# Will this change to a Trainium2 kernel pass its check?

The kernel runs 3 model parts in a row (granite350, mixerl, yuan) on the 8 cores of one Trainium2 chip. It is written with Tile and Bass and kept as a source tree under src/, which a build step joins into one file. The check builds it, runs it in the instruction-level simulator with the race detector on, and compares the outputs with a reference. The source before the change passes.

## The change

~~~diff
--- a/src/order.py
+++ b/src/order.py
@@ -8,16 +8,16 @@
     ("peak", 4, 0), ("weights", 3), ("squares", 6), ("peak", 4, 1), ("split", 5), ("rturn", 1), ("peak", 4, 2), ("resid", 2), ("peak", 4, 3),
     ("squares", 7), ("scales", 6), ("norm", 3), ("project", 6), ("rturn", 2), ("row", 4), ("mix", 3), ("gate", 0), ("peak", 5, 0), ("weights", 4),
     ("send", 3), ("hturn", 0), ("scales", 7), ("peak", 5, 1), ("norm", 4), ("turn", 7), ("down", 0), ("peak", 5, 2), ("split", 6), ("mix", 4),
-    ("gate", 1), ("send", 4), ("peak", 5, 3), ("project", 7), ("hturn", 1), ("row", 5), ("gate", 2), ("peak", 6, 0), ("split", 7), ("down", 1),
-    ("peak", 6, 1), ("hturn", 2), ("peak", 6, 2), ("clear", 1), ("fold", 0), ("down", 2), ("peak", 6, 3), ("weights", 5), ("norm", 5), ("clear", 2),
+    ("gate", 1), ("peak", 5, 3), ("project", 7), ("hturn", 1), ("row", 5), ("gate", 2), ("peak", 6, 0), ("split", 7), ("down", 1), ("peak", 6, 1),
+    ("send", 4), ("hturn", 2), ("peak", 6, 2), ("clear", 1), ("fold", 0), ("down", 2), ("peak", 6, 3), ("weights", 5), ("norm", 5), ("clear", 2),
     ("clear", 3), ("add", 0), ("fold", 1), ("row", 6), ("resid", 3), ("peak", 7, 0), ("mstat", 0, 0), ("rturn", 3), ("add", 1), ("peak", 7, 1),
     ("resid", 4), ("mix", 5), ("peak", 7, 2), ("add", 2), ("mstat", 0, 1), ("mstat", 0, 2), ("peak", 7, 3), ("fold", 2), ("rturn", 4), ("row", 7),
     ("mvec",), ("gate", 3), ("send", 5), ("weights", 6), ("mcenter", 0), ("mscale", 0), ("norm", 6), ("fold", 3), ("hturn", 3), ("mup",), ("down", 3),
     ("mix", 6), ("mdn",), ("mstat", 1, 1), ("mstat", 1, 0), ("resid", 5), ("mstat", 1, 2), ("gate", 4), ("send", 6), ("fold", 4), ("rturn", 5),
-    ("mcenter", 1), ("weights", 7), ("mscale", 1), ("hturn", 4), ("mout",), ("fold", 5), ("norm", 7), ("down", 4), ("add", 3), ("mix", 7),
+    ("mcenter", 1), ("idle", 5), ("weights", 7), ("mscale", 1), ("hturn", 4), ("mout",), ("fold", 5), ("norm", 7), ("down", 4), ("idle", 4), ("add", 3), ("mix", 7),
     ("gate", 5), ("resid", 6), ("fold", 6), ("rturn", 6), ("hturn", 5), ("fold", 7), ("mcup", 2), ("mcup", 3), ("mcup", 0), ("send", 7), ("add", 4),
-    ("mcup", 1), ("mcdn", 0), ("mcdn", 1), ("resid", 7), ("mcdn", 2), ("mbias",), ("madd", 0), ("rturn", 7), ("gate", 6), ("madd", 1), ("mhand", 0),
-    ("mhand", 1), ("home", 0), ("down", 5), ("hturn", 6), ("madd", 2), ("down", 6), ("gate", 7), ("hturn", 7), ("yscale", 1), ("down", 7),
+    ("mcup", 1), ("mcdn", 0), ("mcdn", 1), ("resid", 7), ("mcdn", 2), ("mbias",), ("idle", 14), ("madd", 0), ("rturn", 7), ("gate", 6), ("madd", 1), ("mhand", 0),
+    ("mhand", 1), ("home", 0), ("down", 5), ("hturn", 6), ("madd", 2), ("down", 6), ("idle", 8), ("gate", 7), ("hturn", 7), ("yscale", 1), ("down", 7),
     ("yscale", 0), ("home", 1), ("ygate", 0, 0), ("add", 5), ("yhid", 0, 0), ("ygate", 0, 1), ("yhid", 0, 1), ("add", 6), ("yturn", 0), ("add", 7),
     ("home", 2), ("show", 0), ("ydn", 0, 0), ("ydn", 0, 1), ("show", 1), ("ygate", 1, 1), ("yhid", 1, 1), ("ygate", 1, 0), ("yhid", 1, 0),
     ("show", 2), ("yadd", 0, 0), ("yturn", 1), ("yadd", 0, 1), ("ydn", 1, 0), ("ydn", 1, 1), ("yadd", 1, 0), ("show", 3), ("yadd", 1, 1), ("show", 4),
~~~

## Review

The diff moves ("send", 4) from before ("peak", 5, 3) to after ("peak", 6, 1) in src/order.py and adds four ("idle", n) steps. This look, which follows from the word idle in the diff, is to find which lines of src/ define an idle step and what reads the order list.

~~~text
$ grep -rnE 'idle|order\b|ORDER|getattr|"send"|def send' src
src/outputs.py:6:def send(k, g, at, left):
src/schedule.py:1:from src import order, outputs
src/schedule.py:7:    "consts": consts.emit, "idle": group.idle, "clear": consts.clear, "prepare": prepare.fold, "others": prepare.others, "squares": scales.squares, "scales": scales.scales, "turn": front.turn, "project": front.project, "split": front.split,
src/schedule.py:8:    "peak": attend.peak, "row": attend.row, "weights": attend.weights, "norm": attend.norm, "mix": attend.mix, "send": output.send_mix,
src/schedule.py:22:    for what, *args in order.ORDER:
src/common/home.py:6:def send(k, sends):
src/common/pe.py:14:def idle(k, n, at, left):
src/common/pe.py:15:    left["idle"] = n
src/common/pe.py:18:    for _ in range(left.pop("idle", 0)):
src/order.py:1:ORDER = [
src/order.py:2:    ("consts",), ("squares", 0), ("scales", 0), ("prepare",), ("idle", 8), ("turn", 0), ("squares", 1), ("idle", 10), ("turn", 1), ("project", 0), ("scales", 1), ("squares", 2),
src/order.py:5:    ("scales", 4), ("mix", 0), ("peak", 2, 0), ("turn", 4), ("weights", 1), ("send", 0), ("squares", 5), ("norm", 1), ("peak", 2, 1), ("mix", 1),
src/order.py:6:    ("split", 3), ("send", 1), ("scales", 5), ("row", 2), ("project", 4), ("weights", 2), ("turn", 5), ("norm", 2), ("peak", 3, 0), ("mix", 2),
src/order.py:7:    ("split", 4), ("resid", 0), ("peak", 3, 1), ("project", 5), ("row", 3), ("clear", 0), ("send", 2), ("rturn", 0), ("resid", 1), ("turn", 6),
src/order.py:10:    ("send", 3), ("hturn", 0), ("scales", 7), ("peak", 5, 1), ("norm", 4), ("turn", 7), ("down", 0), ("peak", 5, 2), ("split", 6), ("mix", 4),
src/order.py:11:    ("gate", 1), ("send", 4), ("peak", 5, 3), ("project", 7), ("hturn", 1), ("row", 5), ("gate", 2), ("peak", 6, 0), ("split", 7), ("down", 1),
src/order.py:15:    ("mvec",), ("gate", 3), ("send", 5), ("weights", 6), ("mcenter", 0), ("mscale", 0), ("norm", 6), ("fold", 3), ("hturn", 3), ("mup",), ("down", 3),
src/order.py:16:    ("mix", 6), ("mdn",), ("mstat", 1, 1), ("mstat", 1, 0), ("resid", 5), ("mstat", 1, 2), ("gate", 4), ("send", 6), ("fold", 4), ("rturn", 5),
src/order.py:18:    ("gate", 5), ("resid", 6), ("fold", 6), ("rturn", 6), ("hturn", 5), ("fold", 7), ("mcup", 2), ("mcup", 3), ("mcup", 0), ("send", 7), ("add", 4),
src/granite350/output.py:5:def send_mix(k, t, at, left):
src/build.py:6:module's names by string (globals(), getattr on a module), assignments to another module's names.
src/build.py:52:            if ours and (n not in self.tree.body or getattr(n, "level", 0)):
src/build.py:85:        at = f"{path_of(self.name)}:{getattr(n, 'lineno', 0)}"
src/build.py:116:            outer = [*a.defaults, *filter(None, a.kw_defaults), *getattr(n, "decorator_list", ())]
src/build.py:117:            outer += [x for x in (*(y.annotation for y in args), getattr(n, "returns", None)) if x]
src/build.py:179:    order, begun = [], set()
src/build.py:185:            if x not in begun and (x in m.strong or not any(needs(x, y, set()) for y in begun - set(order))):
src/build.py:187:        order.append(name)
src/build.py:193:    for name in order:
src/build.py:202:    print(f"{target.name}: {len(order)} modules, {len(out)} lines")
~~~

The grep showed that src/schedule.py:22 walks order.ORDER, that "idle" is defined at src/common/pe.py:14, with a loop at line 18 that pops left["idle"], and that "send" is output.send_mix in src/granite350/output.py:5. This look, from the definition of idle, is to find what idle leaves in left and what the loop at line 18 emits.

~~~text
$ cat -n src/common/pe.py | sed -n '1,60p'
1	def product(nc, out, pairs):
2	    for i, (lhs, rhs) in enumerate(pairs):
3	        last = nc.tensor.matmul(out, lhsT=lhs, rhs=rhs, start=i == 0, stop=i == len(pairs) - 1)
4	    return last
5	def turn(nc, out, blocks, ident):
6	    at = 0
7	    for b in blocks:
8	        rows, cols = b.shape
9	        last = nc.tensor.transpose(out[0:cols, at : at + rows], b, ident[0:rows, 0:rows])
10	        at += rows
11	    return last
12	def total(nc, out, parts, ident):
13	    return product(nc, out, [(ident[:], parts[:, r]) for r in range(8)])
14	def idle(k, n, at, left):
15	    left["idle"] = n
16	    return at
17	def fill(k, bank, left):
18	    for _ in range(left.pop("idle", 0)):
19	        k.nc.tensor.matmul(k.banks[bank][:], lhsT=k.t.blank[:, 0:128], rhs=k.t.blank[:], start=True, stop=True)
~~~

The grep placed send_mix at src/granite350/output.py:5. This look, from that entry, is to find which tiles, queues and semaphores send_mix and its neighbours in the file touch.

~~~text
$ cat -n src/granite350/output.py | sed -n '1,60p'
1	from src.common import columns, exchange, pe as group
2	from src.common.arena import GATE
3	from src.common.isa import A, BF, F, P
4	from src.granite350.config import RESIDUAL, SLOTS, TILES
5	def send_mix(k, t, at, left):
6	    nc, m, s = k.nc, k.t, t % SLOTS
7	    nc.gpsimd.wait_ge(*left["mix", t])
8	    if t >= SLOTS:
9	        nc.gpsimd.wait_ge(k.mix_ok[s], exchange.CREDIT * (t // SLOTS))
10	    exchange.gather(k, m.g_mixg[:, s], m.g_mix[:, t], k.mix_in[s])
11	    return at
12	def residual(k, t, at, left):
13	    nc, m, s = k.nc, k.t, t % SLOTS
14	    pe, act, dve, pool = at
15	    b = k.banks[GATE[0]][:, 0:P]
16	    nc.tensor.wait_ge(*left["bank", GATE[0]])
17	    group.fill(k, GATE[0], left)
18	    nc.tensor.wait_ge(k.load["w_o"], 16)
19	    nc.tensor.wait_ge(k.mix_in[s], exchange.PIECE * (t // SLOTS + 1))
20	    group.product(nc, b, [(m.g_mixg[:, s, r], m.g_wo[:, r]) for r in range(8)]).then_inc(k.pe, 1)
21	    nc.vector.wait_ge(k.load["xs"], 16)
22	    nc.vector.wait_ge(k.pe, pe + 1)
23	    nc.vector.scalar_tensor_tensor(out=m.g_x1n[:, t], in0=b, scalar=RESIDUAL, in1=m.g_xs[:, t], op0=A.mult, op1=A.add).then_inc(k.dve, 1)
24	    nc.vector.wait_ge(k.dve, dve + 1)
25	    nc.vector.tensor_copy(m.g_x1b[:, t % 2], m.g_x1n[:, t]).then_inc(k.dve, 1)
26	    nc.scalar.wait_ge(k.dve, dve + 1)
27	    stat = m.g_x1[:, t, 64:65]
28	    nc.scalar.activation(out=m.g_junk1[:, t], in_=m.g_x1n[:, t], func=F.Square, scale=2.0**-4, accum_out=stat).then_inc(k.act, 1)
29	    left["bank", GATE[0]] = (k.dve, dve + 1)
30	    left["x1", t], left["mix read", t] = (k.dve, dve + 2), (k.pe, pe + 1)
31	    return pe + 1, act + 1, dve + 2, pool
32	def turn(k, t, at, left):
33	    nc, m, s = k.nc, k.t, t % SLOTS
34	    pe, act, dve, pool = at
35	    b = k.banks[GATE[1]][:].bitcast(BF)[:, 0:P]
36	    nc.tensor.wait_ge(*left["bank", GATE[1]])
37	    group.fill(k, GATE[1], left)
38	    nc.tensor.wait_ge(*left["x1", t])
39	    group.turn(nc, b, [m.g_x1b[:, t % 2]], m.ident).then_inc(k.pe, 1)
40	    nc.scalar.wait_ge(*left["columns"])
41	    nc.scalar.wait_ge(k.pe, pe + 1)
42	    nc.scalar.activation(out=m.g_x1[:, t, 0:64].bitcast(BF), in_=b, func=F.Copy, scale=columns.col(k, "g_m")).then_inc(k.act, 1)
43	    left["bank", GATE[1]] = (k.act, act + 1)
44	    nc.gpsimd.wait_ge(k.act, act + 1)
45	    if t >= SLOTS:
46	        nc.gpsimd.wait_ge(k.x1_ok[s], exchange.CREDIT * (t // SLOTS))
47	    exchange.gather(k, m.g_x1g[:, s], m.g_x1[:, t], k.x1_in[s])
48	    if t + SLOTS < TILES:
49	        nc.gpsimd.wait_ge(*left["mix read", t])
50	        exchange.credit(k, k.mix_ok[s])
51	    return pe + 1, act + 1, dve, pool
~~~

The grep showed the loop over order.ORDER at src/schedule.py:22. This look, from that line, is to find how the steps are called, what left carries between them and which module serves each step name.

~~~text
$ cat -n src/schedule.py | sed -n '1,60p'
1	from src import order, outputs
2	from src.common import consts, pe as group, stream
3	from src.granite350 import attend, ffn, finish as granite_finish, front, output, plan as granite_plan, prepare, scales
4	from src.mixerl import channels, finish as mixer_finish, norm, plan as mixer_plan, prepare as mixer_prepare, tokens
5	from src.yuan import down, fold, gate, plan as yuan_plan
6	STEPS = {
7	    "consts": consts.emit, "idle": group.idle, "clear": consts.clear, "prepare": prepare.fold, "others": prepare.others, "squares": scales.squares, "scales": scales.scales, "turn": front.turn, "project": front.project, "split": front.split,
8	    "peak": attend.peak, "row": attend.row, "weights": attend.weights, "norm": attend.norm, "mix": attend.mix, "send": output.send_mix,
9	    "resid": output.residual, "rturn": output.turn, "gate": ffn.gate, "hturn": ffn.turn, "down": ffn.down, "add": granite_finish.add, "home": outputs.send, "show": outputs.show,
10	    "mvec": mixer_prepare.spread, "mstat": norm.stats, "mcenter": norm.center, "mscale": norm.scale, "mup": tokens.up, "mdn": tokens.down,
11	    "mout": channels.hand_out, "mbias": channels.add_bias, "mcup": channels.up, "mcdn": channels.down, "madd": mixer_finish.add,
12	    "mhand": mixer_finish.hand_over,
13	    "fold": fold.fold, "yscale": gate.scales, "ygate": gate.gate, "yhid": gate.hidden, "yturn": gate.turn, "ydn": down.down, "yadd": down.add,
14	}
15	def run(k):
16	    for load in granite_plan.loads(k):
17	        stream.issue(k, load)
18	    stream.trickle(k, mixer_plan.loads(k) + yuan_plan.loads(k), 500)
19	    left = {("bank", b): (k.pe, 0) for b in range(8)}
20	    left["junk"], left["rotation"] = (k.act, 0), (k.dve, 0)
21	    at = (0, 0, 0, 0)
22	    for what, *args in order.ORDER:
23	        at = STEPS[what](k, *args, at, left)
~~~

The lines showed that idle only stores left["idle"], that fill emits matmuls into the bank it is given, that run keeps bank tokens in left, and that send_mix waits on mix_ok[s]. From the mapping of gate, hturn and down to ffn at src/schedule.py:9, which gpsimd waits, gathers and credits now come before send 4?

~~~text
$ cat -n src/granite350/ffn.py | sed -n '1,60p'
1	from src.common import exchange, parts, pe as group, rms, swiglu
2	from src.common.arena import GATE
3	from src.common.isa import BF, P
4	from src.granite350.config import EPS, HIDDEN, SLOTS, TILES
5	def gate(k, t, at, left):
6	    nc, m, s = k.nc, k.t, t % SLOTS
7	    pe = at[0]
8	    g, u = (k.banks[b][:, 0:HIDDEN] for b in GATE)
9	    landed = (k.x1_in[s], exchange.PIECE * (t // SLOTS + 1))
10	    half_r, scale = m.g_hr[:, t : t + 1], m.g_cc[:, t : t + 1]
11	    at = rms.gate_scales(k, at, m.g_x1g[:, s, :, 64:65].rearrange("p r o -> p (r o)"), half_r, scale, EPS, landed)
12	    x = [m.g_x1g[:, s, r, 0:64].bitcast(BF) for r in range(8)]
13	    nc.tensor.wait_ge(*left["bank", GATE[0]])
14	    group.fill(k, GATE[0], left)
15	    nc.tensor.wait_ge(k.load["w_gu"], 32)
16	    nc.tensor.wait_ge(*landed)
17	    for b, bank, c in ((g, GATE[0], 0), (u, GATE[1], HIDDEN)):
18	        nc.tensor.wait_ge(*left["bank", bank])
19	        group.product(nc, b, [(x[r], m.g_wgu[:, r, c : c + HIDDEN]) for r in range(8)]).then_inc(k.pe, 1)
20	    at = swiglu.activate(k, (pe + 2, *at[1:]), g, u, half_r, scale, m.g_th[:], m.g_tmp[:], m.g_hid[:], (at[3] - 1, at[3], pe + 1, pe + 2))
21	    left["hidden", t] = (k.dve, at[2])
22	    left["bank", GATE[0]] = left["bank", GATE[1]] = (k.dve, at[2])
23	    left["x1 read", t] = (k.pe, pe + 2)
24	    return at
25	def turn(k, t, at, left):
26	    nc, m = k.nc, k.t
27	    pe, act, dve, pool = at
28	    b = k.banks[GATE[0]][:].bitcast(BF)[:, 0:HIDDEN]
29	    nc.tensor.wait_ge(*left["bank", GATE[0]])
30	    group.fill(k, GATE[0], left)
31	    nc.tensor.wait_ge(*left["hidden", t])
32	    group.turn(nc, b, [m.g_hid[:, j * P : j * P + P] for j in range(2)], m.ident).then_inc(k.pe, 1)
33	    nc.scalar.wait_ge(k.pe, pe + 1)
34	    nc.scalar.copy(m.g_hidt[:].rearrange("p j n -> p (j n)"), b).then_inc(k.act, 1)
35	    left["turned", t] = left["bank", GATE[0]] = (k.act, act + 1)
36	    return pe + 1, act + 1, dve, pool
37	def down(k, t, at, left):
38	    nc, m, s = k.nc, k.t, t % SLOTS
39	    pe, act, dve, pool = at
40	    nc.tensor.wait_ge(k.load["w_d"], 16)
41	    nc.tensor.wait_ge(*left["turned", t])
42	    banks = GATE[1], GATE[0]
43	    for half, b in enumerate(banks):
44	        nc.tensor.wait_ge(*left["bank", b])
45	        group.product(nc, k.banks[b][:], [(m.g_hidt[:, j], m.g_wd[:, j, half * 512 : half * 512 + 512]) for j in range(2)]).then_inc(k.pe, 1)
46	    at = parts.spread(k, parts.GRANITE[t], (pe + 2, act, dve, pool), banks, left)
47	    if t + SLOTS < TILES:
48	        nc.gpsimd.wait_ge(*left["x1 read", t])
49	        exchange.credit(k, k.x1_ok[s])
50	    return at
~~~

In ffn.py, down waits on x1 read and credits x1_ok at lines 48 and 49, and both gate and hturn fill GATE[0] after waiting on its bank token. From fill at src/common/pe.py:17, which steps call fill, who sets the bank tokens, and what are blank, SLOTS, PIECE, CREDIT and GATE?

~~~text
$ grep -rnE 'fill\(|left\["bank"|blank|SLOTS *=|TILES *=|PIECE *=|CREDIT *=|GATE *=|\bGATE,|PIECE,|left\["mix"|left\["bank read|mix_ok|_ok\b' src
src/common/parts.py:9:        nc.vector.wait_ge(k.parts_ok[s], exchange.CREDIT * (q // SLOTS))
src/common/parts.py:10:        nc.scalar.wait_ge(k.parts_ok[s], exchange.CREDIT * (q // SLOTS))
src/common/parts.py:15:    left["bank", banks[0]], left["bank", banks[1]] = (k.dve, dve + 1), (k.act, act + 1)
src/common/parts.py:22:    nc.tensor.wait_ge(*left["bank", bank])
src/common/parts.py:23:    group.fill(k, bank, left)
src/common/parts.py:31:        exchange.credit(k, k.parts_ok[q % SLOTS])
src/common/kit.py:11:        setattr(k, name + "_ok", [nc.alloc_semaphore(f"{name}_ok{s}") for s in range(3)])
src/common/arena.py:5:    "onesb": ((128,), BF), "negb": ((128,), BF), "half": ((8,), F32), "blank": ((512,), BF), "rows": ((128,), BF), "cols": ((28,), F32),
src/common/arena.py:39:FRONT, PEAKS, WEIGHTS, MIXED, GATE = (0, 1), 2, (3, 4), 5, (6, 7)
src/common/consts.py:7:    nc.gpsimd.memset(t.blank[:], 0.0).then_inc(k.pool, 1)
src/common/exchange.py:1:PIECE, CREDIT = 16, 16
src/common/pe.py:17:def fill(k, bank, left):
src/common/pe.py:19:        k.nc.tensor.matmul(k.banks[bank][:], lhsT=k.t.blank[:, 0:128], rhs=k.t.blank[:], start=True, stop=True)
src/granite350/config.py:2:TILES = TOKENS // 128
src/granite350/config.py:7:SLOTS = 3
src/granite350/output.py:7:    nc.gpsimd.wait_ge(*left["mix", t])
src/granite350/output.py:9:        nc.gpsimd.wait_ge(k.mix_ok[s], exchange.CREDIT * (t // SLOTS))
src/granite350/output.py:16:    nc.tensor.wait_ge(*left["bank", GATE[0]])
src/granite350/output.py:17:    group.fill(k, GATE[0], left)
src/granite350/output.py:29:    left["bank", GATE[0]] = (k.dve, dve + 1)
src/granite350/output.py:36:    nc.tensor.wait_ge(*left["bank", GATE[1]])
src/granite350/output.py:37:    group.fill(k, GATE[1], left)
src/granite350/output.py:43:    left["bank", GATE[1]] = (k.act, act + 1)
src/granite350/output.py:46:        nc.gpsimd.wait_ge(k.x1_ok[s], exchange.CREDIT * (t // SLOTS))
src/granite350/output.py:50:        exchange.credit(k, k.mix_ok[s])
src/granite350/front.py:10:    nc.tensor.wait_ge(*left["bank", bank])
src/granite350/front.py:11:    group.fill(k, bank, left)
src/granite350/front.py:17:        left["x turned", t] = left["bank", bank] = (k.dve, dve + 1)
src/granite350/front.py:21:    left["x turned", t] = left["bank", bank] = (k.act, act + 1)
src/granite350/front.py:60:    left["qk", t] = left["bank", FRONT[t % 2]] = (k.act, act + 2)
src/granite350/finish.py:10:    left["y0", t] = left["bank", GATE[0]] = (k.dve, dve + 1)
src/granite350/ffn.py:13:    nc.tensor.wait_ge(*left["bank", GATE[0]])
src/granite350/ffn.py:14:    group.fill(k, GATE[0], left)
src/granite350/ffn.py:18:        nc.tensor.wait_ge(*left["bank", bank])
src/granite350/ffn.py:22:    left["bank", GATE[0]] = left["bank", GATE[1]] = (k.dve, at[2])
src/granite350/ffn.py:29:    nc.tensor.wait_ge(*left["bank", GATE[0]])
src/granite350/ffn.py:30:    group.fill(k, GATE[0], left)
src/granite350/ffn.py:35:    left["turned", t] = left["bank", GATE[0]] = (k.act, act + 1)
src/granite350/ffn.py:44:        nc.tensor.wait_ge(*left["bank", b])
src/granite350/ffn.py:49:        exchange.credit(k, k.x1_ok[s])
(76 lines in all)
~~~

Fill is called from resid, rturn, gate, hturn, front.py:11 and parts.py:23 on the first page of 76 lines, GATE is banks 6 and 7, SLOTS is 3 and PIECE and CREDIT are 16. From src/common/parts.py:23, in which bank does that fill write, when does spread wait on gpsimd, and when is parts_ok credited?

~~~text
$ cat -n src/common/parts.py | sed -n '1,50p'
1	from src.common import exchange, pe as group
2	from src.common.isa import P
3	SLOTS, PIECES = 3, 15
4	GRANITE, MIXER, YUAN = (0, 1, 2, 3, 4, 8, 9, 10), (5, 6, 7), (11, 12, 13, 14)
5	def spread(k, q, at, banks, left):
6	    nc, s = k.nc, q % SLOTS
7	    pe, act, dve, pool = at
8	    if q >= SLOTS:
9	        nc.vector.wait_ge(k.parts_ok[s], exchange.CREDIT * (q // SLOTS))
10	        nc.scalar.wait_ge(k.parts_ok[s], exchange.CREDIT * (q // SLOTS))
11	    nc.vector.wait_ge(k.pe, pe - 1)
12	    nc.vector.tensor_copy(k.t.part[:, s, 0:512], k.banks[banks[0]][:]).then_inc(k.dve, 1)
13	    nc.scalar.wait_ge(k.pe, pe)
14	    nc.scalar.copy(k.t.part[:, s, 512:1024], k.banks[banks[1]][:]).then_inc(k.act, 1)
15	    left["bank", banks[0]], left["bank", banks[1]] = (k.dve, dve + 1), (k.act, act + 1)
16	    nc.gpsimd.wait_ge(k.dve, dve + 1)
17	    nc.gpsimd.wait_ge(k.act, act + 1)
18	    exchange.scatter(k, k.t.parts[:, s], k.t.part[:, s], k.parts_in[s])
19	    return pe, act + 1, dve + 1, pool
20	def collect(k, q, at, bank, left):
21	    nc, s = k.nc, q % SLOTS
22	    nc.tensor.wait_ge(*left["bank", bank])
23	    group.fill(k, bank, left)
24	    nc.tensor.wait_ge(k.parts_in[s], exchange.PIECE * (q // SLOTS + 1))
25	    group.total(nc, k.banks[bank][:, 0:P], k.t.parts[:, s], k.t.ident).then_inc(k.pe, 1)
26	    left["parts read", q] = (k.pe, at[0] + 1)
27	    return at[0] + 1, at[1], at[2], at[3]
28	def release(k, q, left):
29	    if q + SLOTS < PIECES:
30	        k.nc.gpsimd.wait_ge(*left["parts read", q])
31	        exchange.credit(k, k.parts_ok[q % SLOTS])
~~~

Collect waits on the bank token before filling that bank, and spread scatters on gpsimd after dve and act counts. The new fills read k.t.blank late in the run. From src/common/arena.py:5, which bytes does blank occupy, and do g_mix, g_mixg or other tiles share bytes?

~~~text
$ cat -n src/common/arena.py | sed -n '1,75p'
1	from types import SimpleNamespace
2	from src.common.isa import BANK, BF, F32, P
3	CONSTS = {
4	    "ident": ((128,), BF), "mask": ((128,), BF), "mask_t": ((2, 128), BF), "ones": ((128,), F32), "neg": ((128,), F32),
5	    "onesb": ((128,), BF), "negb": ((128,), BF), "half": ((8,), F32), "blank": ((512,), BF), "rows": ((128,), BF), "cols": ((28,), F32),
6	}
7	GRANITE_W = {"g_wo": ((8, 128), BF), "g_wgu": ((8, 512), BF), "g_wd": ((2, 1024), BF)}
8	MIXER_W = {"m_wtu": ((3, 512), BF), "m_wtd": ((4, 384), BF), "m_wup": ((8, 512), BF), "m_wdn": ((4, 1024), BF), "m_row": ((5, 128), BF), "m_vec": ((5, 128), BF)}
9	YUAN_W = {"y_w": ((8, 1376), BF), "y_wd": ((6, 2048), BF), "y_stage": ((2, 1376), BF), "y_fold": ((2, 688), F32)}
10	KEPT = {
11	    "m_bs": ((2, 3, 6), F32), "m_bg": ((2, 8, 18), F32), "g_yall0": ((3, 1024), BF), "g_yall1": ((2, 1024), BF), "g_yall2": ((3, 1024), BF), "m_yall": ((3, 1024), BF),
12	    "g_y": ((8, 128), BF), "m_y": ((3, 128), BF), "part": ((3, 1024), BF), "parts": ((3, 8, 128), BF),
13	}
14	GRANITE_FRONT = {
15	    "g_x": ((8, 1024), BF), "g_wqkv": ((8, 256), BF), "g_gain": ((8,), BF), "g_ga": ((8,), F32), "g_cs": ((8, 3, 32), BF),     "g_rstd": ((8,), F32), "g_junk": ((1024,), BF), "g_xt": ((2, 8, 128), BF), "g_ss": ((8,), F32), "g_csr": ((2, 3, 32), F32), "g_t1": ((3, 2, 32), F32), "g_t2": ((3, 2, 32), F32),
16	    "g_qk": ((2, 192), BF), "g_q": ((8, 2, 128), BF), "g_k": ((1024,), BF), "g_v": ((8, 66), BF), "g_nmx": ((2, 2), F32),
17	    "g_nm": ((2,), BF), "g_p": ((8, 2, 128), BF), "g_rs": ((2,), F32), "g_mixn": ((128,), BF),
18	}
19	GRANITE_FFN = {
20	    "g_xs": ((8, 128), BF), "g_mix": ((8, 128), BF), "g_mixg": ((3, 8, 128), BF), "g_x1n": ((8, 128), F32), "g_x1b": ((2, 128), BF),
21	    "g_junk1": ((8, 128), BF), "g_x1": ((8, 65), F32), "g_x1g": ((3, 8, 65), F32), "g_hr": ((8,), F32), "g_cc": ((8,), F32),
22	    "g_th": ((256,), F32), "g_tmp": ((256,), F32), "g_hid": ((256,), BF), "g_hidt": ((2, 128), BF),
23	}
24	MIXER = {
25	    "m_mv": ((3, 2), F32), "m_rs": ((3,), F32), "m_h": ((3, 128), F32), "m_hb": ((3, 128), BF),
26	    "m_u": ((4, 128), BF), "m_x2": ((3, 128), F32), "m_h2t": ((384,), BF), "m_h2g": ((8, 384), BF), "m_hid": ((4, 384), BF),
27	    "m_junk": ((2, 128), BF), "y_t": ((130,), F32), "y_g": ((8, 130), F32),
28	}
29	YUAN = {
30	    "y_hr": ((2,), F32), "y_cc": ((2,), F32), "y_th": ((2, 688), F32), "y_tmp": ((2, 688), F32), "y_hid": ((2, 688), BF),
31	    "y_hidt": ((2, 6, 128), BF),
32	}
33	YUAN_OUT = {"y_y": ((2, 2, 128), BF), "y_yall0": ((2, 8, 128), BF), "y_yall1": ((2, 8, 128), BF)}
34	LAYOUT = [
35	    ("consts", CONSTS, None), ("granite_w", GRANITE_W, None), ("mixer_w", MIXER_W, None), ("yuan_w", YUAN_W, None), ("kept", KEPT, None),
36	    ("front", GRANITE_FRONT, None), ("ffn", GRANITE_FFN, None), ("mixer", MIXER, "front"), ("yuan", {**MIXER, **YUAN}, "front"), ("yuan_out", YUAN_OUT, "ffn"),
37	]
38	SIZE = {BF: 2, F32: 4}
39	FRONT, PEAKS, WEIGHTS, MIXED, GATE = (0, 1), 2, (3, 4), 5, (6, 7)
40	TOKENS, HIDDEN, MIXED_UP = (0, 1), (0, 1, 2, 3), (4, 5)
41	def bytes_of(shape, dtype):
42	    n = SIZE[dtype]
43	    for d in shape:
44	        n *= d
45	    return (n + 31) // 32 * 32
46	def offsets():
47	    base, end, out = {}, 0, {}
48	    for region, tensors, on in LAYOUT:
49	        at = base[region] = end if on is None else base[on]
50	        for name, (shape, dtype) in tensors.items():
51	            out[name] = at
52	            at += bytes_of(shape, dtype)
53	        end = max(end, at)
54	    return out, end
55	def slab_of(nc):
56	    return nc.sbuf_tensor("slab", [P, offsets()[1] // 4], F32)
57	def open_slab(nc):
58	    table, size = offsets()
59	    start = nc.sbuf_base - size
60	    assert start % 32 == 0
61	    return SimpleNamespace(
62	        **{name: nc.alloc_sbuf_tensor_at(name, [P, *shape], dtype, offset=start + table[name])
63	           for _, tensors, _ in LAYOUT for name, (shape, dtype) in tensors.items()})
64	def open_banks(nc):
65	    return [nc.alloc_psum_tensor(f"bank{i}", [P, BANK], F32) for i in range(8)]
~~~

LAYOUT gives blank its own place in consts and overlays mixer and yuan on front, yuan_out on ffn, so blank shares no bytes. From the peak and row mapping at src/schedule.py:8, does peak 5 3 to peak 6 1 or row 5 issue an operation on gpsimd, which send 4's wait formerly ordered?

~~~text
$ cat -n src/granite350/attend.py | sed -n '1,80p'
1	from src.common import pe as group
2	from src.common.arena import MIXED, PEAKS, WEIGHTS
3	from src.common.isa import A, BF, F, P, X
4	from src.granite350.config import SCALE
5	def jobs(t):
6	    n = (t + 1) * P
7	    return [(0, 2, 0, n)] if t < 2 else [(h, h + 1, a, min(a + 512, n)) for h in range(2) for a in range(0, n, 512)]
8	def peak(k, t, j, at, left):
9	    nc, m = k.nc, k.t
10	    pe, act, dve, pool = at
11	    bank = k.banks[PEAKS]
12	    h0, h1, a, b = jobs(t)[j]
13	    w = b - a
14	    nc.tensor.wait_ge(*left["qk", t])
15	    nc.tensor.wait_ge(*left["bank", PEAKS])
16	    for h in range(h0, h1):
17	        s = bank[:, (h - h0) * w : (h - h0) * w + w]
18	        mm = nc.tensor.matmul(s, lhsT=m.g_q[:, t, h], rhs=m.g_k[:, a:b], start=True, stop=b <= t * P)
19	        if b > t * P:
20	            mm = nc.tensor.matmul(s[:, w - P : w], lhsT=m.ident[:], rhs=m.mask[:], start=False, stop=True)
21	    mm.then_inc(k.pe, 1)
22	    to = m.g_nm[:, h0:h1] if t < 4 else m.g_nmx[:, h0, a // 512 : a // 512 + 1]
23	    nc.vector.wait_ge(k.pe, pe + 1)
24	    nc.vector.tensor_reduce(out=to, in_=bank[:, 0 : (h1 - h0) * w].rearrange("p (h n) -> p h n", n=w), axis=X, op=A.max, negate=True).then_inc(k.dve, 1)
25	    dve += 1
26	    if t >= 4 and j == 3:
27	        nc.vector.wait_ge(k.dve, dve)
28	        nc.vector.tensor_tensor(out=m.g_nm[:], in0=m.g_nmx[:, :, 0], in1=m.g_nmx[:, :, 1], op=A.min).then_inc(k.dve, 1)
29	        dve += 1
30	    left["bank", PEAKS] = (k.dve, dve)
31	    return pe + 1, act, dve, pool
32	def row(k, t, at, left):
33	    nc, m = k.nc, k.t
34	    pe, act, dve, pool = at
35	    bank = k.banks[PEAKS]
36	    nc.tensor.wait_ge(*left["bank", PEAKS])
37	    for h in range(2):
38	        mm = nc.tensor.matmul(bank[64:65, h * P : h * P + P], lhsT=m.g_nm[:, h : h + 1], rhs=m.ident[:], start=True, stop=True)
39	    mm.then_inc(k.pe, 1)
40	    nc.scalar.wait_ge(k.pe, pe + 1)
41	    nc.scalar.copy(m.g_q[64:65, t].rearrange("p h n -> p (h n)"), bank[64:65, 0:256]).then_inc(k.act, 1)
42	    left["row", t] = left["bank", PEAKS] = (k.act, act + 1)
43	    return pe + 1, act + 1, dve, pool
44	def weights(k, t, at, left):
45	    nc, m = k.nc, k.t
46	    pe, act, dve, pool = at
47	    pv = k.banks[MIXED]
48	    pairs = (t + 2) // 2
49	    nc.tensor.wait_ge(*left["bank", WEIGHTS[0]])
50	    group.fill(k, WEIGHTS[0], left)
51	    nc.tensor.wait_ge(*left["row", t])
52	    for p in range(pairs + 1):
53	        if p < pairs:
54	            keys = range(2 * p, min(2 * p + 2, t + 1))
55	            s = k.banks[WEIGHTS[p % 2]]
56	            nc.tensor.wait_ge(*left["bank", WEIGHTS[p % 2]])
57	            for j in keys:
58	                c = (j % 2) * 256
59	                mm = nc.tensor.matmul(s[:, c : c + 256], lhsT=m.g_k[:, j * P : j * P + P], rhs=m.g_q[:, t].rearrange("p h n -> p (h n)"), start=True, stop=j < t)
60	                if j == t:
61	                    mm = nc.tensor.matmul(s[:, c : c + 256], lhsT=m.ident[:], rhs=m.mask_t[:].rearrange("p h n -> p (h n)"), start=False, stop=True)
62	            mm.then_inc(k.pe, 1)
63	            nc.scalar.wait_ge(k.pe, pe + 1 + p)
64	            nc.scalar.activation(out=m.g_p[:, keys[0] : keys[-1] + 1].rearrange("p j h n -> p (j h n)"), in_=s[:, 0 : len(keys) * 256], func=F.Exp, scale=SCALE).then_inc(k.act, 1)
65	            left["bank", WEIGHTS[p % 2]] = (k.act, act + 1 + p)
66	        if p > 0:
67	            if p == 1:
68	                nc.tensor.wait_ge(*left["v", t])
69	                nc.tensor.wait_ge(*left["bank", MIXED])
70	            nc.tensor.wait_ge(k.act, act + p)
71	            for j in range(2 * p - 2, min(2 * p, t + 1)):
72	                for h in range(2):
73	                    mm = nc.tensor.matmul(pv[:, h * 128 : h * 128 + 65], lhsT=m.g_p[:, j, h], rhs=m.g_v[:, j, 0:65], start=j + h == 0, stop=(j, h) == (t, 1))
74	    mm.then_inc(k.pe, 1)
75	    left["mixed", t] = (k.pe, pe + pairs + 1)
76	    return pe + pairs + 1, act + pairs, dve, pool
77	def norm(k, t, at, left):
78	    nc, m = k.nc, k.t
79	    pe, act, dve, pool = at
80	    both = k.banks[MIXED][:, 0:256].rearrange("p (h n) -> p h n", h=2)
~~~

Peak, row and weights as printed issue no gpsimd operation, and weights fills WEIGHTS[0], bank 3, after its bank token. From the gpsimd waits in send_mix and from collect in parts.py, which other steps put work on gpsimd around send 4, and into which banks do add and madd collect?

~~~text
$ grep -rnE 'gpsimd\.|collect\(|exchange\.(gather|scatter)' src
src/main.py:17:            nc.gpsimd.wait_ge(k.sent, 39 * exchange.PIECE)
src/main.py:18:            nc.gpsimd.wait_ge(k.told, 22 * exchange.CREDIT)
src/outputs.py:16:    inc = k.nc.gpsimd.sem_inc
src/outputs.py:18:        k.nc.gpsimd.wait_ge(k.y2_in[g - 3], 2 * PIECE)
src/common/parts.py:16:    nc.gpsimd.wait_ge(k.dve, dve + 1)
src/common/parts.py:17:    nc.gpsimd.wait_ge(k.act, act + 1)
src/common/parts.py:18:    exchange.scatter(k, k.t.parts[:, s], k.t.part[:, s], k.parts_in[s])
src/common/parts.py:20:def collect(k, q, at, bank, left):
src/common/parts.py:30:        k.nc.gpsimd.wait_ge(*left["parts read", q])
src/common/rms.py:6:    nc.gpsimd.wait_ge(k.dve, dve + 1)
src/common/rms.py:7:    nc.gpsimd.tensor_tensor(out=out, in0=out, in1=k.t.half[:, 0 : out.shape[1]], op=A.pow).then_inc(k.pool, 1)
src/common/rms.py:18:    k.nc.gpsimd.wait_ge(k.pool, pool)
src/common/rms.py:19:    k.nc.gpsimd.tensor_scalar(out=scale_u, in0=half_r, scalar1=half_r, scalar2=2.0, op0=A.mult, op1=A.mult).then_inc(k.pool, 1)
src/common/consts.py:7:    nc.gpsimd.memset(t.blank[:], 0.0).then_inc(k.pool, 1)
src/common/consts.py:14:    nc.gpsimd.wait_ge(k.dve, dve + 3)
src/common/consts.py:15:    nc.gpsimd.affine_select(out=t.ident[:], in_=t.onesb[:], pattern=[[-1, 128]], compare_op=A.is_equal, fill=0.0, base=0, channel_multiplier=1).then_inc(k.pool, 1)
src/common/consts.py:16:    nc.gpsimd.wait_ge(k.dve, dve + 5)
src/common/consts.py:17:    nc.gpsimd.affine_select(out=t.mask[:], in_=t.negb[:], pattern=[[1, 128]], compare_op=A.is_gt, fill=0.0, base=0, channel_multiplier=-1).then_inc(k.pool, 1)
src/common/consts.py:19:        nc.gpsimd.affine_select(out=t.mask_t[:, h], in_=t.negb[:], pattern=[[-1, 128]], compare_op=A.is_gt, fill=0.0, base=0, channel_multiplier=1).then_inc(k.pool, 1)
src/common/consts.py:28:    k.nc.gpsimd.memset((k.t.g_yall0, k.t.g_yall1, k.t.g_yall2, k.t.m_yall)[i][:], 0.0).then_inc(k.pool, 1)
src/common/consts.py:29:    k.nc.gpsimd.wait_ge(k.pool, at[3] + 1)
src/common/exchange.py:3:    sent = k.nc.gpsimd.remote_dma_broadcast_einops(out, mine, remote_sem=landed, local_sem=k.sent, repeat=pattern, sizes=sizes or None)
src/common/exchange.py:6:    sent = k.nc.gpsimd.remote_dma_broadcast_einops(out, mine, remote_sem=landed, local_sem=k.sent, rearrange="R p (S f) -> S p R f")
src/common/exchange.py:9:    given = k.nc.gpsimd.remote_sem_update_broadcast(remote_sem=sem, local_sem=k.told)
src/granite350/output.py:7:    nc.gpsimd.wait_ge(*left["mix", t])
src/granite350/output.py:9:        nc.gpsimd.wait_ge(k.mix_ok[s], exchange.CREDIT * (t // SLOTS))
src/granite350/output.py:10:    exchange.gather(k, m.g_mixg[:, s], m.g_mix[:, t], k.mix_in[s])
src/granite350/output.py:44:    nc.gpsimd.wait_ge(k.act, act + 1)
src/granite350/output.py:46:        nc.gpsimd.wait_ge(k.x1_ok[s], exchange.CREDIT * (t // SLOTS))
src/granite350/output.py:47:    exchange.gather(k, m.g_x1g[:, s], m.g_x1[:, t], k.x1_in[s])
src/granite350/output.py:49:        nc.gpsimd.wait_ge(*left["mix read", t])
src/granite350/front.py:33:    nc.gpsimd.wait_ge(*left["rstd", t])
src/granite350/front.py:34:    nc.gpsimd.wait_ge(*left["tables"])
src/granite350/front.py:35:    nc.gpsimd.tensor_scalar(out=m.g_csr[:, t % 2], in0=m.g_cs[:, t], scalar1=rstd, scalar2=None, op0=A.mult).then_inc(k.pool, 1)
src/granite350/finish.py:7:    pe, act, dve, pool = parts.collect(k, parts.GRANITE[t], at, GATE[0], left)
src/granite350/ffn.py:48:        nc.gpsimd.wait_ge(*left["x1 read", t])
src/granite350/prepare.py:18:    nc.gpsimd.wait_ge(k.load["cs"], 32)
src/granite350/prepare.py:19:    nc.gpsimd.tensor_scalar(out=m.g_cs[:, :, 1], in0=m.g_cs[:, :, 2], scalar1=-1.0, scalar2=None, op0=A.mult).then_inc(k.pool, 1)
src/mixerl/norm.py:12:        nc.gpsimd.wait_ge(k.dve, dve + 1)
src/mixerl/norm.py:13:        exchange.gather(k, m.m_bg[:, n], m.m_bs[:, n].rearrange("p i s -> p (i s)"), k.stat_in[n])
(49 lines in all)
~~~

Add collects into GATE[0] at finish.py:7; the printed gpsimd work around send 4 includes rms, front.py:33-35, parts and the x1 read wait at ffn.py:48. The list stopped short of the mixer's collect. From madd at src/schedule.py:11, which bank do the 14 fills enter?

~~~text
$ cat -n src/mixerl/finish.py | sed -n '1,45p'
1	from src.common import exchange, parts, pe as group
2	from src.common.arena import HIDDEN, MIXED_UP
3	from src.common.isa import A, BF, F, P
4	def add(k, i, at, left):
5	    nc, m = k.nc, k.t
6	    bank = MIXED_UP[i % 2]
7	    pe, act, dve, pool = parts.collect(k, parts.MIXER[i], at, bank, left)
8	    nc.vector.wait_ge(*left["x2 + b"])
9	    nc.vector.wait_ge(k.pe, pe)
10	    nc.vector.tensor_tensor(out=m.m_y[:, i], in0=k.banks[bank][:, 0:P], in1=m.m_x2[:, i], op=A.add).then_inc(k.dve, 1)
11	    left["y1", i] = left["bank", bank] = (k.dve, dve + 1)
12	    parts.release(k, parts.MIXER[i], left)
13	    return pe, act, dve + 1, pool
14	def hand_over(k, i, at, left):
15	    nc, m = k.nc, k.t
16	    pe, act, dve, pool = at
17	    bank = HIDDEN[i]
18	    b = k.banks[bank][:].bitcast(BF)[:, 0:P]
19	    nc.tensor.wait_ge(*left["y1", i])
20	    nc.tensor.wait_ge(*left["bank", bank])
21	    group.turn(nc, b, [m.m_y[:, i]], m.ident).then_inc(k.pe, 1)
22	    nc.scalar.wait_ge(*left["y1", i])
23	    nc.scalar.activation(out=m.m_junk[:, i], in_=m.m_y[:, i], func=F.Square, scale=2.0**-4, accum_out=m.y_t[:, P + i : P + i + 1]).then_inc(k.act, 1)
24	    nc.vector.wait_ge(k.pe, pe + 1)
25	    nc.vector.tensor_copy(m.y_t[:, i * 64 : i * 64 + 64].bitcast(BF), b).then_inc(k.dve, 1)
26	    left["bank", bank] = (k.dve, dve + 1)
27	    if i == 1:
28	        nc.gpsimd.wait_ge(k.act, act + 1)
29	        nc.gpsimd.wait_ge(k.dve, dve + 1)
30	        exchange.gather(k, m.y_g[:], m.y_t[:], k.yt_in)
31	    return pe + 1, act + 1, dve + 1, pool
~~~

The madd 0 collect enters MIXED_UP[0], bank 4, and its sum writes columns 0 to 127 while each fill writes the whole bank. From that and front.py:35, which writes g_csr on gpsimd, who reads g_csr, and which other steps use MIXED_UP or set a bank token there?

~~~text
$ grep -rnE 'g_csr|MIXED_UP|m\.g_mixn|left\["(bank|mix)", [^]]*\][^)]* = |def (project|split|add_bias|hand_out|down|up|mix|activate)|swiglu\.activate|vector.*g_rs\b' src
src/common/parts.py:15:    left["bank", banks[0]], left["bank", banks[1]] = (k.dve, dve + 1), (k.act, act + 1)
src/common/arena.py:15:    "g_x": ((8, 1024), BF), "g_wqkv": ((8, 256), BF), "g_gain": ((8,), BF), "g_ga": ((8,), F32), "g_cs": ((8, 3, 32), BF),     "g_rstd": ((8,), F32), "g_junk": ((1024,), BF), "g_xt": ((2, 8, 128), BF), "g_ss": ((8,), F32), "g_csr": ((2, 3, 32), F32), "g_t1": ((3, 2, 32), F32), "g_t2": ((3, 2, 32)
src/common/arena.py:40:TOKENS, HIDDEN, MIXED_UP = (0, 1), (0, 1, 2, 3), (4, 5)
src/common/swiglu.py:2:def activate(k, at, g, u, half_r, scale, th, tmp, out, ready):
src/granite350/output.py:29:    left["bank", GATE[0]] = (k.dve, dve + 1)
src/granite350/output.py:43:    left["bank", GATE[1]] = (k.act, act + 1)
src/granite350/front.py:17:        left["x turned", t] = left["bank", bank] = (k.dve, dve + 1)
src/granite350/front.py:21:    left["x turned", t] = left["bank", bank] = (k.act, act + 1)
src/granite350/front.py:23:def project(k, t, at, left):
src/granite350/front.py:35:    nc.gpsimd.tensor_scalar(out=m.g_csr[:, t % 2], in0=m.g_cs[:, t], scalar1=rstd, scalar2=None, op0=A.mult).then_inc(k.pool, 1)
src/granite350/front.py:40:    cos = m.g_csr[:, t % 2, 0:1].unsqueeze(1).broadcast_to([P, 3, 2, 32])
src/granite350/front.py:44:        sin = m.g_csr[:, t % 2, 1 + s : 2 + s].broadcast_to([P, 3, 32])
src/granite350/front.py:51:def split(k, t, at, left):
src/granite350/front.py:60:    left["qk", t] = left["bank", FRONT[t % 2]] = (k.act, act + 2)
src/granite350/finish.py:10:    left["y0", t] = left["bank", GATE[0]] = (k.dve, dve + 1)
src/granite350/ffn.py:20:    at = swiglu.activate(k, (pe + 2, *at[1:]), g, u, half_r, scale, m.g_th[:], m.g_tmp[:], m.g_hid[:], (at[3] - 1, at[3], pe + 1, pe + 2))
src/granite350/ffn.py:22:    left["bank", GATE[0]] = left["bank", GATE[1]] = (k.dve, at[2])
src/granite350/ffn.py:35:    left["turned", t] = left["bank", GATE[0]] = (k.act, act + 1)
src/granite350/ffn.py:37:def down(k, t, at, left):
src/granite350/prepare.py:28:    left["columns"] = left["bank", PEAKS] = (k.dve, at[2])
src/granite350/attend.py:30:    left["bank", PEAKS] = (k.dve, dve)
src/granite350/attend.py:42:    left["row", t] = left["bank", PEAKS] = (k.act, act + 1)
src/granite350/attend.py:65:            left["bank", WEIGHTS[p % 2]] = (k.act, act + 1 + p)
src/granite350/attend.py:82:    nc.vector.reciprocal(m.g_rs[:], both[:, :, 64:65].rearrange("p h o -> p (h o)")).then_inc(k.dve, 1)
src/granite350/attend.py:85:    nc.vector.tensor_tensor(out=m.g_mixn[:].rearrange("p (h n) -> p h n", h=2), in0=both[:, :, 0:64], in1=r, op=A.mult).then_inc(k.dve, 1)
src/granite350/attend.py:88:def mix(k, t, at, left):
src/granite350/attend.py:93:    group.turn(nc, b, [m.g_mixn[:]], m.ident).then_inc(k.pe, 1)
src/granite350/attend.py:96:    left["mix", t] = left["bank", MIXED] = (k.act, act + 1)
src/mixerl/tokens.py:5:def up(k, at, left):
src/mixerl/tokens.py:19:    left["u"] = left["bank", TOKENS[0]] = (k.act, act + 4)
src/mixerl/tokens.py:21:def down(k, at, left):
src/mixerl/tokens.py:35:    left["bank", TOKENS[1]] = (k.dve, dve + 3)
src/mixerl/channels.py:2:from src.common.arena import HIDDEN, MIXED_UP, TOKENS
src/mixerl/channels.py:5:def hand_out(k, at, left):
src/mixerl/channels.py:17:    left["bank", bank] = (k.dve, dve + 1)
src/mixerl/channels.py:21:def add_bias(k, at, left):
src/mixerl/channels.py:27:def up(k, j, at, left):
src/mixerl/channels.py:38:    left["hid", j] = left["bank", HIDDEN[j]] = (k.act, act + 1)
src/mixerl/channels.py:40:def down(k, i, at, left):
src/mixerl/channels.py:43:    banks = (MIXED_UP, HIDDEN[0:2], HIDDEN[2:4])[i]
(50 lines in all)
~~~

The grep showed that front.py:40 and 44 read g_csr, that mix hands its bank and token to act, and that channels.py:43 gives MIXED_UP to mcdn 0; the body of that step was not read. What does the check report for the changed kernel?

## Verdict

1. The change moves send 4 behind down 1 and peak 6 1 and adds four idle steps. 2. Idle only sets left["idle"]; the next fill spends it (pe.py:14-19). The next fills are weights 7 (bank 3), add 3 (GATE[0]), madd 0 (bank 4) and gate 7 (GATE[0]). Each waits for the bank token first (attend.py:49, parts.py:22, ffn.py:13). Fill increments nothing, so counts stay. Blank has its own bytes in the arena. 3. Fill clears a whole bank. Down and spread hand both GATE banks on with tokens (parts.py:15). For bank 4, channels.py:43 names mcdn 0; its body was not read, so this is likely closed. 4. Gpsimd order: down 1 waits for its own copies and x1 read 1 (ffn.py:48); gate 2 needs x1 from rturn 2, already sent. The lines read show none needing mix 4 gathered, and resid 4 comes later, so no cycle appears. 5. Credit: send 4 waits for mix_ok[1] at 16, given in rturn 1; the next credit, in rturn 4, follows resid 4, which needs send 4. 6. Project 7 on gpsimd overwrites g_csr[1] without send 4's wait ahead. Gate 1's rms wait on dve (rms.py:6) stands before it and after project 5, likely covering the readers at front.py:40-44. 7. g_mix[:, 4] is overlaid by yuan_out, whose steps come far later. The heaviest risk is the wider fill on bank 4; it likely comes out safe.

Forecast: passes.

## The check

~~~text
tile_stack_granite350_mixerl_yuan.py: 37 modules, 1054 lines
Relative error of output 0 in the simulator: 1.579e-03
Relative error of output 1 in the simulator: 3.309e-03
Relative error of output 2 in the simulator: 4.403e-03
1 passed
~~~

## What the pass rests on

The check passed with relative errors of 1.579e-03, 3.309e-03 and 4.403e-03, though the pass names no reason. The choice is the bank token wait ahead of fill in collect, parts.py:22-23. Does the kernel still pass when the fill stands before that wait?

In collect, the tensor engine's wait on left["bank", bank] at parts.py:22 stands ahead of the fill at line 23. For add 3 the bank is GATE[0], which down 4 has just filled and which spread copies on act at parts.py:14. With the wait moved behind the fill, the four new idle products write the whole bank while nothing orders them after that copy. The sum itself stays guarded. The kernel should fail with a data race between the fill's matmul and the act copy of down 4.

~~~diff
--- a/src/common/parts.py
+++ b/src/common/parts.py
@@ -19,8 +19,8 @@
     return pe, act + 1, dve + 1, pool
 def collect(k, q, at, bank, left):
     nc, s = k.nc, q % SLOTS
+    group.fill(k, bank, left)
     nc.tensor.wait_ge(*left["bank", bank])
-    group.fill(k, bank, left)
     nc.tensor.wait_ge(k.parts_in[s], exchange.PIECE * (q // SLOTS + 1))
     group.total(nc, k.banks[bank][:, 0:P], k.t.parts[:, s], k.t.ident).then_inc(k.pe, 1)
     left["parts read", q] = (k.pe, at[0] + 1)
~~~

The build should succeed and the simulator should stop with a PsumBankConflict on PSUM bank 6, between a fill matmul of the tensor engine from pe.py:19 and the scalar copy at parts.py:14, likely in the add 3 step.

~~~text
tile_stack_granite350_mixerl_yuan.py: 37 modules, 1054 lines
E   concourse.bass_interp.WorkerRaceCondition: Worker process crashed during simulation: 1 (exit code 1), 2 (exit code 1), 4 (exit code 1), 5 (exit code 1), 6 (exit code 1), 7 (exit code 1), 8 (exit code 1)
E   Worker 1 raised bass_rust.PsumBankConflict: PSUM bank conflict (core 0): Activation READ(bank6) and the earlier PE WRITE(bank6) both use PSUM bank 6, partitions 0-31, and nothing orders them: the earlier instruction is PE instruction #573 and engine Activation is only synchronized with PE instructions through #572. Two engines may not access one 2048-byte PSUM bank within the same 32-partition quadrant at the same time, reads included and whether or not their bytes overlap (here partitions 0-127 on PE and 0-127 on Activation): the bank is one single-ported RAM per partition and the hardware does not arbitrate. On trn2 the NEFF runs to completion and NRT reports TRAINIUM_NC_ERROR_TYPE_PSUM_COLLISION (NRT_EXEC_COMPLETED_WITH_ERR, code 1004), a colliding read can return corrupted data and a colliding Activation or DVE write is mostly dropped; measured for every pairing of a PE write, an Activation read or write and a DVE read or write in one block, clean across quadrants and across banks. Order the two with a semaphore wait, or put them on different banks. (neuron-cc's scheduler fen
E   Prior Instruction I-2135 :  PE Matmult out=[dt.float32@bank6_set:[[512, 128], [1, 512]]] in=[dt.bfloat16@timed_kernel/blank_102_set:[[512, 128], [1, 512]], dt.bfloat16@timed_kernel/blank_102_set:[[512, 128], [1, 128]]] start_tensor_calc=True stop_tensor_calc=True tile_size=(128, 128) tile_position=(0, 0)  layer=timed_kernel
E   Current Instruction I-2129 : ACT TensorCopy wait:S[pe]>=135 out=[dt.bfloat16@timed_kernel/part_126_set+1536:[[3072, 128], [1, 512]]] in=[dt.float32@bank6_set:[[512, 128], [1, 512]]]  update:S[act]++1 layer=timed_kernel
E   Prior WRITE AP: PhysicalAccessPattern(ap=[[512, 128], [1, 512]], offset=0, dtype=dt.float32, dynamic_ap_info=None, memref='bank6', memsetref='bank6_set', shape_register=None, bass_ap=None)
E   Current READ AP: PhysicalAccessPattern(ap=[[512, 128], [1, 512]], offset=0, dtype=dt.float32, dynamic_ap_info=None, memref='bank6', memsetref='bank6_set', shape_register=None, bass_ap=None)
E   Prior Instruction Traceback:
E     File "test_sim_stack_granite350_mixerl_yuan.py", line 1161, in test_tile_stack_granite350_mixerl_yuan
E       _rtest()
E     File "test_sim_stack_granite350_mixerl_yuan.py", line 867, in test_tile_stack_granite350_mixerl_yuan
E       _ret = tile_stack_granite350_mixerl_yuan_kernel(tc, ins, outs)
E     File "src/main.py:16, in tile_stack_granite350_mixerl_yuan_kernel
E       schedule__run(k)
E     File "src/schedule.py:23, in schedule__run
E       at = schedule__STEPS[what](k, *args, at, left)
E     File "src/granite350/finish.py:7, in granite350_finish__add
E       pe, act, dve, pool = common_parts__collect(k, common_parts__GRANITE[t], at, common_arena__GATE[0], left)
E     File "src/common/parts.py:22, in common_parts__collect
E       common_pe__fill(k, bank, left)
E     File "src/common/pe.py:19, in common_pe__fill
E       k.nc.tensor.matmul(k.banks[bank][:], lhsT=k.t.blank[:, 0:128], rhs=k.t.blank[:], start=True, stop=True)
E   Current Instruction Traceback:
E     File "test_sim_stack_granite350_mixerl_yuan.py", line 1161, in test_tile_stack_granite350_mixerl_yuan
E       _rtest()
E     File "test_sim_stack_granite350_mixerl_yuan.py", line 867, in test_tile_stack_granite350_mixerl_yuan
E       _ret = tile_stack_granite350_mixerl_yuan_kernel(tc, ins, outs)
E     File "src/main.py:16, in tile_stack_granite350_mixerl_yuan_kernel
E       schedule__run(k)
E     File "src/schedule.py:23, in schedule__run
E       at = schedule__STEPS[what](k, *args, at, left)
E     File "src/granite350/ffn.py:46, in granite350_ffn__down
E       at = common_parts__spread(k, common_parts__GRANITE[t], (pe + 2, act, dve, pool), banks, left)
E     File "src/common/parts.py:14, in common_parts__spread
E       nc.scalar.copy(k.t.part[:, s, 512:1024], k.banks[banks[1]][:]).then_inc(k.act, 1)
E   (The other workers' errors are in this exception's `raised`, and on stderr.)
1 failed
~~~

## Why

In the changed kernel, collect in src/common/parts.py waits on the bank token at line 22 before fill at line 23 writes the whole bank. With the two swapped, worker 1 raised PsumBankConflict: in add, a fill matmul and the scalar copy at parts.py:14, issued by down, both use bank 6 and nothing orders them. That run bears out the wait in collect for bank 6. It does not isolate the same wait for bank 4 in madd 0, the waits before the fills in weights and gate, or the move of send 4; for these there are only the reading and the pass. In these runs, the kernel with collect's bank wait ahead of its fill passed, and the one with that fill ahead of the wait failed on bank 6.

Read before the verdict: src/common/pe.py:1-60, src/granite350/output.py:1-60, src/schedule.py:1-60, src/granite350/ffn.py:1-60, src/common/parts.py:1-50, src/common/arena.py:1-75, src/granite350/attend.py:1-80, src/mixerl/finish.py:1-45.
